# Will this change to a Trainium2 kernel pass its check?

The kernel runs 3 model parts in a row (bertb, ebf, cerebras) on the 8 cores of one Trainium2 chip. It is written with Tile and Bass and kept as a source tree under src/, which a build step joins into one file. The check builds it, runs it in the instruction-level simulator with the race detector on, and compares the outputs with a reference. The source before the change passes.

## The change

~~~diff
--- a/src/bertb/ffn.py
+++ b/src/bertb/ffn.py
@@ -1,5 +1,5 @@
 from src.bertb.config import LOC, WIDE
-from src.bertb.plan import ATT, B_DOWN, B_O
+from src.bertb.plan import ATT, B_DOWN, B_O, PE_VEC
 from src.common import stream
 from src.common.mm import accumulate, pair
 from src.common.types import ACT
@@ -11,10 +11,13 @@
         return [pair(k.arena, bank, 128)[:, b] for b in range(2)]
     return [k.arena.bank(bank, 64, 384, row0=64 * b) for b in range(2)]
 def pads(k, n):
-    k.nc.gpsimd.memset(k.t["rows1"][:], 0.0).then_inc(k.s.pool, 1)
+    k.nc.gpsimd.wait_ge(k.s.pe, PE_VEC)
     for name in ("recv", "x1T", "hidT"):
         k.nc.gpsimd.memset(k.t[name][:, :, LOC:], 0.0).then_inc(k.s.pool, 1)
-    return n._replace(pool=n.pool + 4)
+    return n._replace(pool=n.pool + 3)
+def zero_rows(k, n):
+    k.nc.gpsimd.memset(k.t["rows1"][:], 0.0).then_inc(k.s.pool, 1)
+    return n._replace(pool=n.pool + 1)
 def residual(k):
     nc, s, t = k.nc, k.s, k.t
     nc.tensor.wait_ge(s.first["own"], 64)
@@ -26,12 +29,12 @@
             part = slice(384 * b, 384 * b + 384)
             accumulate(nc, ps, [(t["ident"][0:rows, 0:m], t["own"][0:rows, i, part])], stop=False)
             accumulate(nc, ps, [(t["ones"][:, 0:m], t["rows0"][:, B_O + 384 * b : B_O + 384 * b + 384])], start=False, stop=False)
-def project(k, n):
+def project(k, n, pool):
     nc, s, t = k.nc, k.s, k.t
     wo = [k.u[f"bertb_wo{h}"] for h in range(2)]
     for w in wo:
         stream.arrived(nc.tensor, s, w)
-    nc.tensor.wait_ge(s.pool, n.pool)
+    nc.tensor.wait_ge(s.pool, pool)
     for i in ORDER:
         nc.tensor.wait_ge(s.rx["mix0b" if i == 0 else "mix0a"], 16)
         for r in range(8):
--- a/src/common/consts.py
+++ b/src/common/consts.py
@@ -18,7 +18,7 @@
         ],
     )
 def load_id(nc, s, t):
-    nc.gpsimd.dma_start(out=t["pid"][:], in_=bass.AP(nc.partition_id_tensor, 0, [[0, 128], [1, 1]])).then_inc(s.first["pid"], 16)
+    nc.sync.dma_start(out=t["pid"][:], in_=bass.AP(nc.partition_id_tensor, 0, [[0, 128], [1, 1]])).then_inc(s.first["pid"], 16)
 def emit(nc, s, n, t):
     nc.vector.memset(t["rows0"][:], 0.0).then_inc(s.dve, 1)
     nc.vector.memset(t["vec_rows"][:], 0.0).then_inc(s.dve, 1)
--- a/src/schedule.py
+++ b/src/schedule.py
@@ -40,9 +40,9 @@
             cerebras(k, n, pid)
         store(tc, outs, dram, t)
 def first_loads(k):
+    consts.load_id(k.nc, k.s, k.t)
     load.first_sync(k)
     load.first_act(k)
-    consts.load_id(k.nc, k.s, k.t)
 def bertb(k, pid):
     nc, s, t = k.nc, k.s, k.t
     n = consts.emit(nc, s, Counts(), t)
@@ -55,15 +55,17 @@
     stream.load(nc, s, [u for u in k.u.values() if u.after <= bertb_plan.PE_OUT])
     n = project.frames(k, n)
     n = project.emit(k, n)
+    n = ffn.pads(k, n)
     n = attend.emit(k, n)
     n = attend.send_segs(k, n)
     n = attend.send_rest(k, n)
-    n = ffn.pads(k, n)
+    padded = n.pool
+    n = ffn.zero_rows(k, n)
     load.late_sync(k)
     ebf_load.rows(k, n.pool)
     ffn.residual(k)
     n = vec.transpose(nc, s, n, k.arena, t["vec_rows"], t["ident"], t["vec"], 4)
-    n = ffn.project(k, n)
+    n = ffn.project(k, n, padded)
     stream.load(nc, s, [u for u in k.u.values() if bertb_plan.PE_OUT < u.after <= ebf_plan.PE_ATTEND])
     n = norms.norm_a(k, n)
     n = taps.gate(k, n)
~~~

## Review

The diff moves ffn.pads before attend.emit in src/schedule.py, splits off zero_rows, and moves the pid load to the sync queue. This read asks which calls surround these in src/schedule.py and in what order they are issued.

~~~text
$ cat -n src/schedule.py | sed -n '1,80p'
1	from contextlib import ExitStack
2	from src.bertb import attend, ffn, load, norms, output, project
3	from src.bertb import plan as bertb_plan
4	from src.cerebras import attend as cer_attend
5	from src.cerebras import fold
6	from src.cerebras import load as cer_load
7	from src.cerebras import mlp as cer_mlp
8	from src.cerebras import out as cer_out
9	from src.cerebras import output as cer_output
10	from src.cerebras import plan as cer_plan
11	from src.cerebras import project as cer_project
12	from src.common import arena as A
13	from src.common import consts, exchange, sems, stream, vec
14	from src.common.kernel import Kernel
15	from src.common.types import BF16, Counts
16	from src.ebf import attend as ebf_attend
17	from src.ebf import gate, hand, merge, mlp, norm_in, taps
18	from src.ebf import load as ebf_load
19	from src.ebf import output as ebf_output
20	from src.ebf import plan as ebf_plan
21	from src.ebf import project as ebf_project
22	def run(tc, ins, outs):
23	    nc = tc.nc
24	    with ExitStack() as stack:
25	        arena = A.Arena(nc, stack)
26	        t = consts.tensors(arena) | bertb_plan.tensors(arena) | ebf_plan.tensors(arena) | cer_plan.tensors(arena)
27	        shapes = {"y0": [1280, 768], "y1": [768, 768], "y1_all": [256, 768], "xpad": [264, 768], "pbpad": [12, ebf_plan.PB]}
28	        dram = {name: nc.dram_tensor(f"{name}_rows", shape, BF16) for name, shape in shapes.items()}
29	        k = Kernel(nc, sems.alloc(tc), t, {}, arena, ins, dram)
30	        done = {(k.s.done, 1): [dram["y0"][:]], (k.s.done, 2): [dram["y1"][:]], (k.s.done, 3): [t["y2_all0"][:]]}
31	        rest = done[k.s.done, 4] = [x[:] for name, x in t.items() if name != "y2_all0"] + [arena.psum[:]]
32	        rest += [dram[x][:] for x in ("y1_all", "xpad", "pbpad")]
33	        with tc.tile_critical(name="stack", done=done):
34	            first_loads(k)
35	            pid = nc.sync.partition_id()
36	            k.u.update(stream.place(arena, bertb_plan.units(ins) + ebf_plan.units(ins, dram["pbpad"], pid) + cer_plan.units(ins, pid)))
37	            rest += [u.tensor[:] for u in k.u.values()]
38	            n = bertb(k, pid)
39	            n = ebf(k, n, pid)
40	            cerebras(k, n, pid)
41	        store(tc, outs, dram, t)
42	def first_loads(k):
43	    load.first_sync(k)
44	    load.first_act(k)
45	    consts.load_id(k.nc, k.s, k.t)
46	def bertb(k, pid):
47	    nc, s, t = k.nc, k.s, k.t
48	    n = consts.emit(nc, s, Counts(), t)
49	    load.first_pool(k)
50	    load.rows_sync(k)
51	    load.own_sync(k, pid)
52	    vec.load(nc, s, k.ins, t["vec_rows"])
53	    cer_load.columns(k, pid)
54	    ebf_load.position_bias(k)
55	    stream.load(nc, s, [u for u in k.u.values() if u.after <= bertb_plan.PE_OUT])
56	    n = project.frames(k, n)
57	    n = project.emit(k, n)
58	    n = attend.emit(k, n)
59	    n = attend.send_segs(k, n)
60	    n = attend.send_rest(k, n)
61	    n = ffn.pads(k, n)
62	    load.late_sync(k)
63	    ebf_load.rows(k, n.pool)
64	    ffn.residual(k)
65	    n = vec.transpose(nc, s, n, k.arena, t["vec_rows"], t["ident"], t["vec"], 4)
66	    n = ffn.project(k, n)
67	    stream.load(nc, s, [u for u in k.u.values() if bertb_plan.PE_OUT < u.after <= ebf_plan.PE_ATTEND])
68	    n = norms.norm_a(k, n)
69	    n = taps.gate(k, n)
70	    n = taps.merge(k, n)
71	    before_up = n
72	    ffn.up(k, n)
73	    n = ffn.down(k, before_up)
74	    n = norms.norm_m1(k, n, bertb_plan.PE_DOWN + 1)
75	    return taps.select(k, n)
76	def ebf(k, n, pid):
77	    n = norm_in.emit(k, n)
78	    n = ebf_project.keys(k, n)
79	    n = ebf_project.values(k, n)
80	    ebf_project.send(k, n)
~~~

The order in src/schedule.py is project.frames, project.emit, attend.emit, send_segs, send_rest, then pads at line 61. The change raises the pool count by 3 before attend.emit. This read of src/bertb/attend.py asks which waits there use s.pool and n.pool, and whether constants are used instead.

~~~text
$ cat -n src/bertb/attend.py | sed -n '1,80p'
1	from src.bertb import project
2	from src.bertb.config import LOC, SEG0, T
3	from src.bertb.project import windows
4	from src.common import exchange
5	from src.common.mm import accumulate
6	from src.common.types import ACT, ALU, AX
7	CHUNKS = (("a", 1024, 256), ("a", 512, 512), ("b", 256, 480), ("a", 0, 512), ("b", 0, 256))
8	KEYS = ((0, 512), (512, 512), (1024, 256))
9	N_KEY = T // 128
10	N_UNIT = sum(-(-q // 128) for _, _, q in CHUNKS)
11	RING = 4
12	def units(c):
13	    _, q0, nq = CHUNKS[c]
14	    return [(q0 + u, min(128, nq - u)) for u in range(0, nq, 128)]
15	def unit0(c):
16	    return sum(len(units(i)) for i in range(c))
17	def mix_bank(c):
18	    return 7 - c % 2
19	def score(k, c, u, piece):
20	    nc, att = k.nc, k.s.att
21	    head, (q, m) = CHUNKS[c][0], units(c)[u]
22	    key, n = KEYS[piece]
23	    j = 3 * (unit0(c) + u) + piece
24	    ps = k.arena.bank(j % 3, m, n)
25	    pair = (k.t[f"q{head}"][:, q : q + m], k.t[f"k{head}"][:, key : key + n])
26	    accumulate(nc, ps, [pair], after=(att["mx"], j - 2) if j >= 3 else None).then_inc(att["sc"], 1)
27	    nc.vector.wait_ge(att["sc"], j + 1)
28	    nc.vector.tensor_reduce(k.t["pm"][0:m, j % 12 : j % 12 + 1], ps, AX.X, ALU.max).then_inc(att["mx"], 1)
29	def negate(k, c, u):
30	    nc, att = k.nc, k.s.att
31	    m, g = units(c)[u][1], unit0(c) + u
32	    nc.vector.wait_ge(att["mx"], 3 * g + 3)
33	    if g >= 8:
34	        nc.vector.wait_ge(att["rw"], g - 7)
35	    nc.vector.tensor_reduce(k.t["nm"][0:m, g % 8 : g % 8 + 1], k.t["pm"][0:m, 3 * g % 12 : 3 * g % 12 + 3], AX.X, ALU.max, negate=True).then_inc(att["nm"], 1)
36	def turn(k, c, u):
37	    nc, att = k.nc, k.s.att
38	    m, g = units(c)[u][1], unit0(c) + u
39	    nc.tensor.wait_ge(att["nm"], g + 1)
40	    if u == 0 and c >= 2:
41	        nc.tensor.wait_ge(att["mv"], c - 1)
42	    row = k.arena.bank(mix_bank(c), 1, m, 128 * u, row0=64)
43	    nc.tensor.matmul(row, k.t["nm"][0:m, g % 8 : g % 8 + 1], k.t["ident"][0:m, 0:m], start=True, stop=True).then_inc(att["rw"], 1)
44	def row_copy(k, c):
45	    head, q0, nq = CHUNKS[c]
46	    k.nc.scalar.wait_ge(k.s.att["rw"], unit0(c + 1))
47	    k.nc.scalar.copy(k.t[f"q{head}"][64:65, q0 : q0 + nq], k.arena.bank(mix_bank(c), 1, nq, row0=64)).then_inc(k.s.att["rc"], 1)
48	def turned(k, e):
49	    nc, att = k.nc, k.s.att
50	    c, i = e // N_KEY, e % N_KEY
51	    head, q0, nq = CHUNKS[c]
52	    if i == 0:
53	        nc.tensor.wait_ge(att["rc"], c + 1)
54	    keys, queries = k.t[f"k{head}"][:, 128 * i : 128 * i + 128], k.t[f"q{head}"][:, q0 : q0 + nq]
55	    accumulate(nc, k.arena.bank(3 + e % 3, 128, nq), [(keys, queries)], after=(att["ex"], e - 2) if e >= 3 else None).then_inc(att["st"], 1)
56	def exponential(k, c, i):
57	    nc, att = k.nc, k.s.att
58	    nq, e = CHUNKS[c][2], N_KEY * c + i
59	    nc.scalar.wait_ge(att["st"], e + 1)
60	    if e >= RING:
61	        nc.scalar.wait_ge(att["av"], e - RING + 1)
62	    nc.scalar.activation(out=k.t["pt"][:, e % RING, 0:nq], in_=k.arena.bank(3 + e % 3, 128, nq), func=ACT.Exp).then_inc(att["ex"], 1)
63	def product(k, c, i):
64	    nc, att = k.nc, k.s.att
65	    head, _, nq = CHUNKS[c]
66	    e = N_KEY * c + i
67	    values, exps = k.t["vab"][:, i, "ab".index(head), :], k.t["pt"][:, e % RING, 0:nq]
68	    accumulate(
69	        nc, k.arena.bank(mix_bank(c), 128, nq), [(values, exps)], start=i == 0, stop=i == N_KEY - 1, after=(att["ex"], e + 1)
70	    ).then_inc(att["av"], 1)
71	def log_sum(k, n, c):
72	    nc, s, att, t = k.nc, k.s, k.s.att, k.t
73	    nq = CHUNKS[c][2]
74	    nc.scalar.wait_ge(att["av"], N_KEY * (c + 1))
75	    if c:
76	        nc.scalar.wait_ge(att["mv"], c)
77	    nc.scalar.activation(out=t["rinv"][:, 0:nq], in_=k.arena.bank(mix_bank(c), 64, nq, row0=64), func=ACT.Ln).then_inc(s.act, 1)
78	def inverse(k, n, c):
79	    rinv = k.t["rinv"][:, 0 : CHUNKS[c][2]]
80	    k.nc.scalar.wait_ge(k.s.act, n.act + 2 * c + 1)
~~~

The diff shows that attend.emit, send_segs and send_rest all follow the new place of pads. This read takes lines 81 to 160 of src/bertb/attend.py and asks what gpsimd work and pool waits stand there.

~~~text
$ cat -n src/bertb/attend.py | sed -n '81,160p'
81	    k.nc.scalar.activation(out=rinv, in_=rinv, func=ACT.Exp, scale=-1.0).then_inc(k.s.act, 1)
82	def mix(k, n, c):
83	    nc, s, att, t = k.nc, k.s, k.s.att, k.t
84	    head, q0, nq = CHUNKS[c]
85	    num, rinv = k.arena.bank(mix_bank(c), 64, nq), t["rinv"][:, 0:nq]
86	    nc.vector.wait_ge(s.act, n.act + 2 * c + 2)
87	    if head == "a":
88	        if q0 == 0:
89	            nc.vector.wait_ge(s.pool, n.pool + 1)
90	        nc.vector.tensor_tensor(t["mixa"][:, q0 : q0 + nq], num, rinv, ALU.mult).then_inc(att["mv"], 1)
91	        return
92	    dve = n.dve + 2 * (c // 2 - 1)
93	    for half in range(2):
94	        nc.vector.tensor_scalar(t["kept"][:, half, 0:nq], rinv, t["par"][0:64, 1 - half : 2 - half], None, ALU.mult).then_inc(s.dve, 1)
95	    for half in range(2):
96	        nc.vector.wait_ge(s.dve, dve + 1 + half)
97	        out = t["send"][64:128]
98	        if q0 == 0:
99	            out, by = out[:, :, 32 * half : 32 * half + 32], lambda ap: ap.rearrange("p (r q) -> p r q", r=8)
100	        else:
101	            out = out[:, :, 64:].rearrange("p r (g q) -> p g r q", g=3)[:, :, :, 20 * half : 20 * half + 20]
102	            by = lambda ap: ap.rearrange("p (g r q) -> p g r q", g=3, r=8)
103	        op = nc.vector.tensor_tensor(out, by(num), by(t["kept"][:, half, 0:nq]), ALU.mult)
104	    op.then_inc(att["mv"], 1)
105	PIECES = [(c, u, piece) for c in range(len(CHUNKS)) for u in range(len(units(c))) for piece in range(3)]
106	EARLY = 12
107	def step(j):
108	    return (j - EARLY) * 25 // 30 if j < 42 else 26 + (j - 42) * 3 // 2
109	def ahead(c, i):
110	    out = [(score, *PIECES[j]) for j in range(EARLY, len(PIECES)) if step(j) == N_KEY * c + i]
111	    if i in (5, 6) and c + 1 < len(CHUNKS):
112	        u = len(units(c + 1))
113	        out += [(turn, c + 1, j) for j in range(u) if (j == u - 1) == (i == 6)]
114	    return out
115	def run(k, item):
116	    item[0](k, *item[1:])
117	    if item[0] is score and item[3] == 2:
118	        negate(k, *item[1:3])
119	def emit(k, n):
120	    nc, s = k.nc, k.s
121	    nc.tensor.wait_ge(s.act, n.act)
122	    nc.tensor.wait_ge(s.dve, n.dve)
123	    nc.tensor.wait_ge(s.pool, 12)
124	    nc.scalar.preload_act_table_set("natural_log_exp_and_others")
125	    nc.scalar.wait_ge(s.pe, n.pe)
126	    nc.vector.wait_ge(s.pe, n.pe)
127	    for edge in (slice(SEG0 - 4, SEG0), slice(T, T + 8)):
128	        nc.vector.memset(k.t["mixa"][:, edge], 0.0)
129	    for c in range(3):
130	        for piece in PIECES[4 * c : 4 * c + 4]:
131	            run(k, (score, *piece))
132	        project.values(k, n, c)
133	    turn(k, 0, 0)
134	    turn(k, 0, 1)
135	    row_copy(k, 0)
136	    n = project.half_of_b(k, n)
137	    nc.tensor.wait_ge(s.act, n.act + 3)
138	    n = n._replace(pe=n.pe + 3, act=n.act + 3)
139	    for e in range(3):
140	        turned(k, e)
141	    for c in range(len(CHUNKS)):
142	        for i in range(N_KEY):
143	            exponential(k, c, i)
144	            if i == 1 and c:
145	                log_sum(k, n, c - 1)
146	            if i == 3 and c:
147	                inverse(k, n, c - 1)
148	                mix(k, n, c - 1)
149	            for item in ahead(c, i):
150	                if item == (score, 2, 0, 0):
151	                    nc.tensor.wait_ge(s.dve, n.dve)
152	                run(k, item)
153	            if i == 6 and c + 1 < len(CHUNKS):
154	                row_copy(k, c + 1)
155	            product(k, c, i)
156	            if N_KEY * c + i + 3 < N_KEY * len(CHUNKS):
157	                turned(k, N_KEY * c + i + 3)
158	    log_sum(k, n, c)
159	    inverse(k, n, c)
160	    mix(k, n, c)
~~~

Two pool waits are printed in src/bertb/attend.py: line 123 waits for the constant 12, and line 89 waits for n.pool + 1 before mixa is written at q0 == 0. The rest of the file after line 160 was not shown. This read asks which gpsimd access line 89 guards and which counts send_segs and send_rest use.

~~~text
$ cat -n src/bertb/attend.py | sed -n '160,215p'
160	    mix(k, n, c)
161	    return n._replace(act=n.act + 2 * len(CHUNKS), dve=n.dve + 4)
162	def send_segs(k, n):
163	    nc, s, t = k.nc, k.s, k.t
164	    nc.gpsimd.wait_ge(s.att["mv"], 2)
165	    nc.gpsimd.wait_ge(s.pool, n.pool)
166	    segs = windows(t["mixa"], SEG0 - 4, 40).rearrange("p (g r) q -> p g r q", g=3)
167	    nc.gpsimd.tensor_copy(t["send"][0:64, :, 64:].rearrange("p r (g q) -> p g r q", g=3), segs).then_inc(s.pool, 1)
168	    nc.gpsimd.wait_ge(s.att["mv"], 3)
169	    nc.gpsimd.wait_ge(s.pool, n.pool + 1)
170	    scatter(k, slice(64, LOC), "mix0a")
171	    return n._replace(pool=n.pool + 1)
172	def send_rest(k, n):
173	    nc, s, t = k.nc, k.s, k.t
174	    nc.gpsimd.wait_ge(s.att["mv"], 4)
175	    nc.gpsimd.tensor_copy(t["send"][0:64, :, 0:64], t["mixa"][:, 0:SEG0].rearrange("p (r q) -> p r q", r=8)).then_inc(s.pool, 1)
176	    nc.gpsimd.wait_ge(s.att["mv"], 5)
177	    nc.gpsimd.wait_ge(s.pool, n.pool + 1)
178	    scatter(k, slice(0, 64), "mix0b")
179	    return n._replace(pool=n.pool + 1)
180	def scatter(k, cols, sem):
181	    exchange.scatter(k, k.t["recv"][:, :, cols], k.t["send"][:, :, cols], sem, "R p S f -> S p R f")
~~~

The lines printed so far do not show who else increments s.pool or waits on it, nor whether gpsimd stands in line ahead of pads. This grep over src/ asks for the places that name s.pool, n.pool or a pool field.

~~~text
$ grep -rnE 's\.pool|n\.pool|pool=|\.pool\b' src
src/ebf/norm_in.py:9:    norm.stats(nc, s, n.dve, n.pool, halves(x), t["stat"], LOC, 16, EPS, t["par"], shift=False)
src/ebf/norm_in.py:10:    norm.apply(nc, s, n.dve + 3, n.pool + 2, t["xhat"][:], x, t["stat"], LOC, 16)
src/ebf/norm_in.py:21:    return n._replace(dve=n.dve + 10, pool=n.pool + 2, act=n.act + 6, pe=n.pe + 2)
src/ebf/hand.py:13:    norm.stats(nc, s, n.dve, n.pool, halves(x), t["stat"], m, 0, EPS, t["par"], shift=False)
src/ebf/hand.py:14:    norm.apply(nc, s, n.dve + 3, n.pool + 2, t["xhat3"][:], x, t["stat"], m, 0)
src/ebf/hand.py:15:    return n._replace(dve=n.dve + 4, pool=n.pool + 2)
src/ebf/mlp.py:11:    norm.stats(nc, s, n.dve, n.pool, x, t["stat"], OWN, 0, EPS, t["par"], shift=False)
src/ebf/mlp.py:12:    norm.apply(nc, s, n.dve + 3, n.pool + 2, halves(t["xhat2"][:]), x, t["stat"], OWN, 0)
src/ebf/mlp.py:15:    return n._replace(dve=n.dve + 4, pool=n.pool + 2, act=n.act + 1)
src/ebf/project.py:33:    nc.tensor.wait_ge(s.pool, n.pool)
src/ebf/merge.py:62:    nc.tensor.wait_ge(s.pool, n.pool)
src/ebf/gate.py:29:    return n._replace(pe=n.pe + 26, act=n.act + 24, dve=n.dve + 5, pool=n.pool + 1)
src/ebf/gate.py:53:    nc.gpsimd.tensor_tensor(t["var_g"][:, 1:2], t["var_g"][:, 0:1], t["par"][0:LOC, 4:5], ALU.pow).then_inc(s.pool, 1)
src/ebf/gate.py:54:    nc.vector.wait_ge(s.pool, n.pool + 1)
src/ebf/taps.py:6:    k.nc.gpsimd.wait_ge(k.s.pool, n.pool)
src/ebf/taps.py:8:    k.nc.gpsimd.tensor_scalar(b_q, b_q, 0.125, None, ALU.mult).then_inc(k.s.pool, 1)
src/ebf/taps.py:10:    return n._replace(pool=n.pool + 13)
src/ebf/taps.py:13:    k.nc.gpsimd.tensor_scalar(mid, mid, 1.0, None, ALU.add).then_inc(k.s.pool, 1)
src/ebf/taps.py:14:    k.nc.gpsimd.wait_ge(k.s.pool, n.pool + 1)
src/ebf/taps.py:16:    return n._replace(pool=n.pool + 13)
src/ebf/taps.py:18:    k.nc.gpsimd.memset(k.t["ones_f"][:], 1.0).then_inc(k.s.pool, 1)
src/ebf/taps.py:20:        k.nc.gpsimd.memset(k.t[name][..., first:], 0.0).then_inc(k.s.pool, 1)
src/ebf/taps.py:21:    k.nc.gpsimd.wait_ge(k.s.pool, n.pool + 4)
src/ebf/taps.py:22:    k.nc.gpsimd.tensor_copy(k.t["sel"][:, 0:OWN].rearrange("p (g q) -> p g q", g=3), own(k.t["ident"][0:LOC, 0:LOC])).then_inc(k.s.pool, 1)
src/ebf/taps.py:23:    return n._replace(pool=n.pool + 5)
src/ebf/taps.py:25:    k.nc.gpsimd.wait_ge(k.s.pool, n.pool)
src/ebf/taps.py:26:    k.nc.gpsimd.memset(k.t["prob"][96:128], 0.0).then_inc(k.s.pool, 1)
src/ebf/taps.py:27:    k.nc.gpsimd.wait_ge(k.s.pool, n.pool + 1)
src/ebf/taps.py:28:    return n._replace(pool=n.pool + 1)
src/ebf/taps.py:32:        k.nc.gpsimd.memset(k.t[name][:, :, OWN:], 0.0).then_inc(k.s.pool, 1)
src/ebf/taps.py:33:    return n._replace(pool=n.pool + 2)
src/ebf/taps.py:39:        k.nc.gpsimd.tensor_tensor(t[out][:, c], eye, tap.unsqueeze(2).broadcast_to(shape), ALU.mult).then_inc(k.s.pool, 1)
src/ebf/attend.py:70:    k.nc.scalar.wait_ge(k.s.pool, n.pool)
src/ebf/load.py:10:    nc.sync.wait_ge(s.pool, pool)
src/schedule.py:63:    ebf_load.rows(k, n.pool)
src/common/norm.py:16:    nc.gpsimd.tensor_scalar(col(VAR), col(VAR), eps, None, ALU.add).then_inc(s.pool, 1)
src/common/norm.py:17:    nc.gpsimd.wait_ge(s.pool, pool + 1)
src/common/norm.py:18:    nc.gpsimd.tensor_tensor(col(RSTD), col(VAR), par[0:m, 4:5], ALU.pow).then_inc(s.pool, 1)
src/common/norm.py:21:    nc.gpsimd.wait_ge(s.pool, pool)
src/common/norm.py:22:    nc.gpsimd.tensor_scalar(col(SHIFT), col(MEAN), col(RSTD), -1.0, ALU.mult, ALU.mult).then_inc(s.pool, 1)
(92 lines in all)
~~~

Line 165 of src/bertb/attend.py makes gpsimd wait for n.pool before the segment copy, and line 89 waits for n.pool + 1, so both follow the count that pads now raises; the grep ran to 92 lines and was cut. Pads now first waits for PE_VEC on s.pe. This read asks where src/bertb/plan.py sets PE_VEC and where the padded tiles lie.

~~~text
$ cat -n src/bertb/plan.py | sed -n '1,80p'
1	from concourse import bass
2	from src.bertb.config import D, HALF, LOC, T, WIDE
3	from src.common import arena as A
4	from src.common.stream import Unit, by_chunks
5	from src.common.types import BF16, F32
6	PAD = T + 8
7	def tensors(arena):
8	    first = [
9	        ("xs", [128, 10, D], BF16, 0),
10	        ("xT", [128, 6, PAD], BF16, 15360),
11	        ("wkqv", [128, 3, 6, 192], BF16, 30816),
12	        ("ka", [128, T], BF16, 42336),
13	        ("kb", [128, T], BF16, 44896),
14	        ("qa", [128, T], BF16, 47456),
15	        ("qbn", [64, PAD], BF16, 50016),
16	        ("qb", [128, 8 * HALF], BF16, 52608),
17	        ("vab", [128, 10, 2, 128], BF16, 54080),
18	        ("recv", [128, 8, WIDE], BF16, 59200),
19	        ("rows0", [128, 2112], BF16, 62272),
20	        ("own", [120, 2, D], BF16, 67136),
21	        ("gm_bm", [120, 2, D], BF16, 70208),
22	        ("pm", [128, 12], F32, 73280),
23	        ("nm", [128, 16], BF16, 73344),
24	        ("y0a", [128, 384], BF16, 73568),
25	        ("y0b", [120, D], BF16, 75104),
26	    ]
27	    over_xs = [
28	        ("pt", [128, 4, 512], BF16, 0),
29	        ("mixa", [64, PAD], BF16, 4096),
30	        ("send", [128, 8, LOC], BF16, 6688),
31	        ("rinv", [64, 512], F32, 9632),
32	        ("kept", [64, 2, 480], F32, 11680),
33	    ]
34	    ffn = [
35	        ("zhat0", [128, 384], BF16, 15392),
36	        ("zhat1", [120, D], BF16, 16896),
37	        ("x1T", [128, 6, WIDE], BF16, 18432),
38	        ("hidT", [128, 24, WIDE], BF16, 20736),
39	        ("tmp0", [128, 384], F32, 15392),
40	        ("gm_bm0", [128, 2, 384], BF16, 33024),
41	        ("tmp1", [120, D], F32, 29952),
42	    ]
43	    return A.table(arena, A.WORK, A.END, first + over_xs + ffn)
44	PE_PROJECT, PE_ATTEND, PE_VEC, PE_OUT, PE_NORM, PE_UP, PE_DOWN, PE_END = 0, 16, 19, 22, 24, 28, 52, 57
45	ATT = {"sc": 48, "mx": 48, "nm": 16, "rw": 16, "rc": 5, "st": 50, "ex": 50, "av": 50, "mv": 5}
46	B_KQV, B_O, B_DOWN = 0, 576, 1344
47	def units(ins):
48	    wo, up, down = ins["bertb_w_o"], ins["bertb_w_up"], ins["bertb_w_down"]
49	    lo, hi = slice(0, 64), slice(64, 128)
50	    out = []
51	    for h in range(2):
52	        a = bass.AP(wo, 128 * h * D, [[D, 64], [192 * D, 4], [1, D]])
53	        b = bass.AP(wo, 64 * D, [[D, 64], [192 * D, 4], [1, D]])
54	        out.append(Unit(f"bertb_wo{h}", [128, 4, D], [(lo, a), (hi, b)], PE_NORM))
55	    for b in range(4):
56	        src = up[:, 768 * b : 768 * b + 768].rearrange("(k p) n -> p k n", p=128)
57	        out.append(Unit(f"bertb_up{b}", [128, 6, 768], by_chunks(src, 3), PE_UP + 6 * b + 6))
58	    for b in range(4):
59	        src = down[768 * b : 768 * b + 768, :].rearrange("(k p) n -> p k n", p=128)
60	        out.append(Unit(f"bertb_down{b}", [128, 6, D], by_chunks(src, 3), PE_DOWN + b + 2))
61	    return out
~~~

PE_VEC is 19 (src/bertb/plan.py line 44). With WIDE 192, taken from 20736 - 18432 = 2304 bytes = 6 x 192 x 2, x1T lies at 18432 and hidT at 20736, inside xT at 15360 to 30816. Hazards: an xT reader still live at pe 19; a pe 19 that needs gpsimd work behind pads (deadlock); pool counts; pid's queue. This read asks who reads xT and what reaches pe 19.

~~~text
$ cat -n src/bertb/project.py | sed -n '1,80p'
1	from concourse import bass
2	from src.bertb.config import HEAD, SEG0, T
3	from src.bertb.plan import B_KQV
4	from src.common.mm import accumulate
5	from src.common.types import ACT, ALU
6	CHUNKS = ((0, 512), (512, 512), (1024, 256))
7	SELECT = 8
8	def frames(k, n):
9	    nc, s, t = k.nc, k.s, k.t
10	    nc.gpsimd.wait_ge(s.pool, n.pool)
11	    for name in ("qa", "ka", "kb", "qb"):
12	        nc.gpsimd.memset(t[name][64:128, :], 0.0).then_inc(s.pool, 1)
13	    nc.gpsimd.wait_ge(s.pool, n.pool + 4)
14	    for head in range(2):
15	        nc.gpsimd.memset(t["vab"][:, :, head, HEAD:], 1.0).then_inc(s.pool, 1)
16	    nc.gpsimd.wait_ge(s.pool, n.pool + 6)
17	    for name in ("ka", "kb"):
18	        nc.gpsimd.memset(t[name][64:65, :], 1.0).then_inc(s.pool, 1)
19	    return n._replace(pool=n.pool + 8)
20	def select(k, n):
21	    nc, s, par = k.nc, k.s, k.t["par"]
22	    rows = k.t["rows0"][0:1, B_KQV : B_KQV + 576].rearrange("p (i c) -> p i c", i=3)
23	    nc.vector.wait_ge(s.first["row"], 48)
24	    nc.vector.wait_ge(s.dve, n.dve)
25	    for i, (w, p) in enumerate([(rows, 1)] + [(k.t["wkqv"][:, i], 128) for i in range(3)]):
26	        if i:
27	            nc.vector.wait_ge(s.first["w" + "kqv"[i - 1]], 16)
28	        nc.vector.tensor_scalar(w[:, :, 0:64], w[:, :, 0:64], par[0:p, 1:2], None, ALU.mult).then_inc(s.dve, 1)
29	        nc.vector.wait_ge(s.dve, n.dve + 2 * i + 1)
30	        nc.vector.scalar_tensor_tensor(w[:, :, 0:64], w[:, :, 128:192], par[0:p, 0:1], w[:, :, 0:64], ALU.mult, ALU.add).then_inc(s.dve, 1)
31	def transposes(k, n, lo, hi):
32	    nc, s, t = k.nc, k.s, k.t
33	    for i in range(lo, hi):
34	        bank = i % 4
35	        nc.tensor.wait_ge(s.first[f"x{i // 2}"], 16)
36	        if i >= 4:
37	            nc.tensor.wait_ge(s.act if i % 2 else s.dve, (n.act if i % 2 else n.dve) + evacs(i - 4))
38	        for c in range(6):
39	            op = nc.tensor.transpose(k.arena.bank16(bank, 128, 128, 128 * c), t["xs"][:, i, 128 * c : 128 * c + 128], t["ident"][:])
40	        op.then_inc(s.pe, 1)
41	        src = k.arena.bank16(bank, 128, 768).rearrange("p (c q) -> p c q", c=6)
42	        dst = t["xT"][:, :, 128 * i : 128 * i + 128]
43	        pe = n.pe + i + 2 * (i // 4) + 1
44	        if i % 2:
45	            nc.scalar.wait_ge(s.pe, pe)
46	            nc.scalar.copy(dst, src).then_inc(s.act, 1)
47	        else:
48	            nc.vector.wait_ge(s.pe, pe)
49	            nc.vector.tensor_copy(dst, src).then_inc(s.dve, 1)
50	def evacs(i):
51	    return i // 2 + 1 + 2 * (i // 4) + (SELECT if i % 2 == 0 and i >= 4 else 0)
52	def chunk(k, n, c):
53	    nc, s, t = k.nc, k.s, k.t
54	    lo, size = CHUNKS[c]
55	    done = min(4 * c + 4, 10)
56	    for j in range(2):
57	        g = 2 * c + j
58	        if c == 0:
59	            nc.tensor.wait_ge(s.dve, n.dve + 2 + 4 + 2 * j)
60	        if j == 0:
61	            nc.tensor.wait_ge(s.act, n.act + done // 2 + g)
62	            nc.tensor.wait_ge(s.dve, n.dve + done // 2 + g + (SELECT if c else 0))
63	        ps = k.arena.bank(4 + g % 4, 128, size)
64	        accumulate(nc, ps, [(t["wkqv"][:, j, i, 0:128], t["xT"][:, i, lo : lo + size]) for i in range(6)], stop=False)
65	        bias = t["rows0"][:, B_KQV + 192 * j : B_KQV + 192 * j + 128]
66	        accumulate(nc, ps, [(bias, t["ones"][:, 0:size])], start=False).then_inc(s.pe, 1)
67	        nc.vector.wait_ge(s.pe, n.pe + done + g + 1)
68	        nc.scalar.wait_ge(s.pe, n.pe + done + g + 1)
69	        a, b = (t["ka"], t["kb"]) if j == 0 else (t["qa"], t["qbn"])
70	        scale = 0.125 if j else 1.0
71	        nc.vector.tensor_scalar(a[0:64, lo : lo + size], ps[0:64], scale, None, ALU.mult).then_inc(s.dve, 1)
72	        nc.scalar.activation(out=b[0:64, lo : lo + size], in_=ps[64:128], func=ACT.Copy, scale=scale).then_inc(s.act, 1)
73	def emit(k, n):
74	    k.nc.tensor.wait_ge(k.s.pool, 4)
75	    for c in range(3):
76	        transposes(k, n, 4 * c, min(4 * c + 4, 10))
77	        if c == 0:
78	            select(k, n._replace(dve=n.dve + 2))
79	        chunk(k, n, c)
80	    return n._replace(pe=n.pe + 16, act=n.act + 11, dve=n.dve + 11 + SELECT)
~~~

In project.emit, the xT reads of chunk (line 64) end by pe count 16 (line 80). Lines 11 to 18 hold the gpsimd memsets of frames, with gpsimd waits on s.pool at lines 13 and 16; the remaining values and half_of_b, which src/bertb/attend.py calls at lines 132 and 136, are not printed. This read asks whether they use gpsimd, whether they read xT after their third pe increment, and what they wait for.

~~~text
$ cat -n src/bertb/project.py | sed -n '81,140p'
81	def values(k, n, c):
82	    nc, s, t = k.nc, k.s, k.t
83	    lo, size = CHUNKS[c]
84	    tiles = size // 128
85	    if c == 2:
86	        nc.tensor.wait_ge(s.act, n.act + 1)
87	    for i in range(tiles):
88	        ps = k.arena.bank(4 + c % 2, 128, 128, 128 * i)
89	        accumulate(nc, ps, [(t["xT"][:, j, lo + 128 * i : lo + 128 * i + 128], t["wkqv"][:, 2, j, 0:128]) for j in range(6)], stop=False)
90	        op = accumulate(nc, ps, [(t["ones"][:, 0:128], t["rows0"][:, B_KQV + 384 : B_KQV + 512])], start=False)
91	    op.then_inc(s.pe, 1)
92	    nc.scalar.wait_ge(s.pe, n.pe + c + 1)
93	    v = k.arena.bank(4 + c % 2, 128, size).rearrange("p (i h c) -> p i h c", i=tiles, h=2)
94	    nc.scalar.copy(t["vab"][:, 4 * c : 4 * c + tiles, :, 0:HEAD], v).then_inc(s.act, 1)
95	def half_of_b(k, n):
96	    nc, s, par = k.nc, k.s, k.t["par"]
97	    nc.vector.memset(k.t["qbn"][:, T:], 0.0).then_inc(s.dve, 1)
98	    nc.vector.wait_ge(s.act, n.act)
99	    nc.vector.wait_ge(s.dve, n.dve + 1)
100	    out = k.t["qb"][0:64, :]
101	    tokens = k.t["qbn"][:, 0:SEG0].rearrange("p (r q) -> p r q", r=8)
102	    parts = (
103	        (out[:, 0:256].rearrange("p (r q) -> p r q", r=8), lambda half: tokens[:, :, 32 * half : 32 * half + 32]),
104	        (out[:, 256:].rearrange("p (w q) -> p w q", w=24), lambda half: windows(k.t["qbn"], SEG0 - 4 + 20 * half, 20)),
105	    )
106	    for dst, src in parts:
107	        nc.vector.tensor_scalar(dst, src(0), par[0:64, 1:2], None, ALU.mult).then_inc(s.dve, 1)
108	    for i, (dst, src) in enumerate(parts):
109	        nc.vector.wait_ge(s.dve, n.dve + 2 + i)
110	        nc.vector.scalar_tensor_tensor(dst, src(1), par[0:64, 0:1], dst, ALU.mult, ALU.add).then_inc(s.dve, 1)
111	    return n._replace(dve=n.dve + 5)
112	def windows(tensor, first, width):
113	    rows, cols = tensor.shape
114	    return bass.AP(tensor, first, [[cols, rows], [32, 24], [1, width]])
~~~

The lines of src/bertb/project.py printed so far do not show what the pid load and the first pool increments are. The diff moves load_id to the sync queue in src/common/consts.py. This read asks who raises pool to 12 before attend.emit, who waits on s.first pid, and whether gpsimd holds work on it ahead of pads.

~~~text
$ cat -n src/common/consts.py | sed -n '1,60p'
1	from concourse import bass
2	from src.common import arena as A
3	from src.common.types import ALU, BF16, F32, U32
4	def tensors(arena):
5	    return A.table(
6	        arena, A.CONST, A.DIAG,
7	        [
8	            ("ident", [128, 128], BF16, 0),
9	            ("flip", [128, 128], BF16, 256),
10	            ("ones", [128, 512], BF16, 512),
11	            ("vec", [128, 384], F32, 1536),
12	            ("vec_rows", [128, 3, 128], BF16, 3072),
13	            ("par", [128, 8], F32, 3840),
14	            ("pid", [128, 1], U32, 3872),
15	            ("pid_f", [128, 1], F32, 3904),
16	            ("bit", [128, 1], U32, 3936),
17	            ("stat", [128, 32], F32, 3968),
18	        ],
19	    )
20	def load_id(nc, s, t):
21	    nc.gpsimd.dma_start(out=t["pid"][:], in_=bass.AP(nc.partition_id_tensor, 0, [[0, 128], [1, 1]])).then_inc(s.first["pid"], 16)
22	def emit(nc, s, n, t):
23	    nc.vector.memset(t["rows0"][:], 0.0).then_inc(s.dve, 1)
24	    nc.vector.memset(t["vec_rows"][:], 0.0).then_inc(s.dve, 1)
25	    nc.vector.memset(t["ones"][:], 1.0).then_inc(s.dve, 1)
26	    nc.vector.memset(t["par"][:, 4:5], -0.5).then_inc(s.dve, 1)
27	    nc.gpsimd.memset(t["ident"][:], 0.0).then_inc(s.pool, 1)
28	    nc.gpsimd.memset(t["flip"][:], 0.0).then_inc(s.pool, 1)
29	    nc.gpsimd.wait_ge(s.pool, n.pool + 2)
30	    for name, base, step, width in (("ident", 0, -1, 128), ("flip", -119, 1, 128)):
31	        nc.gpsimd.affine_select(
32	            out=t[name][:], in_=t[name][:], compare_op=ALU.not_equal, fill=1.0, base=base, pattern=[[step, width]], channel_multiplier=1
33	        ).then_inc(s.pool, 1)
34	    par, pid_f = t["par"], t["pid_f"]
35	    nc.vector.wait_ge(s.first["pid"], 16)
36	    nc.vector.tensor_copy(pid_f[:], t["pid"][:]).then_inc(s.dve, 1)
37	    nc.vector.tensor_scalar(t["bit"][:], t["pid"][:], 1, None, ALU.bitwise_and).then_inc(s.dve, 1)
38	    nc.vector.wait_ge(s.dve, n.dve + 6)
39	    nc.vector.tensor_scalar(par[:, 2:3], pid_f[:], 0.5, None, ALU.is_gt).then_inc(s.dve, 1)
40	    nc.vector.tensor_scalar(par[:, 3:4], pid_f[:], 6.5, None, ALU.is_lt).then_inc(s.dve, 1)
41	    nc.vector.tensor_copy(par[:, 0:1], t["bit"][:]).then_inc(s.dve, 1)
42	    nc.vector.wait_ge(s.dve, n.dve + 9)
43	    nc.vector.tensor_scalar(par[:, 1:2], par[:, 0:1], -1.0, 1.0, ALU.mult, ALU.add).then_inc(s.dve, 1)
44	    return n._replace(pool=n.pool + 4, dve=n.dve + 10)
~~~

The printed code answers: values and half_of_b hold no gpsimd work, and line 91 of src/bertb/project.py counts each xT group, so pe 17 to 19 end the xT reads; pool is 4 from consts.emit plus 8 from frames, 12 before pads, and vector alone was seen waiting for pid. This grep asks which lines touch recv, x1T, hidT, rows1, xT or pid, and which pool waits are constants.

~~~text
$ grep -rnE '"(recv|x1T|hidT|rows1|xT|pid)"|PE_VEC|s\.pool, ([2-9]|1[0-9])|first_sync|first_act|first_pool' src
src/ebf/mlp.py:48:        accumulate(nc, ps, [(t["ones"][:, 0:128], t["rows1"][:, B_DOWN + 384 * b : B_DOWN + 384 * b + 384])], start=False, stop=False)
src/ebf/project.py:37:        accumulate(nc, ps, [(t["ones"][:, 0:128], t["rows1"][:, B_V + 384 * b : B_V + 384 * b + 384])], stop=False)
src/ebf/merge.py:49:        accumulate(nc, ps, [(t["ones"][:, 0:128], t["rows1"][:, B_MERGE + 384 * b : B_MERGE + 384 * b + 384])], start=False, stop=False)
src/ebf/plan.py:28:            ("rows1", [128, 2304], BF16, 0),
src/ebf/load.py:12:        nc.sync.dma_start(out=k.t["rows1"][0:1, col : col + 768], in_=bass.AP(k.ins[name], 0, [[768, 1], [1, 768]])).then_inc(s.first["row1"], 16)
src/schedule.py:43:    load.first_sync(k)
src/schedule.py:44:    load.first_act(k)
src/schedule.py:49:    load.first_pool(k)
src/common/consts.py:14:            ("pid", [128, 1], U32, 3872),
src/common/consts.py:21:    nc.gpsimd.dma_start(out=t["pid"][:], in_=bass.AP(nc.partition_id_tensor, 0, [[0, 128], [1, 1]])).then_inc(s.first["pid"], 16)
src/common/consts.py:35:    nc.vector.wait_ge(s.first["pid"], 16)
src/common/consts.py:36:    nc.vector.tensor_copy(pid_f[:], t["pid"][:]).then_inc(s.dve, 1)
src/common/consts.py:37:    nc.vector.tensor_scalar(t["bit"][:], t["pid"][:], 1, None, ALU.bitwise_and).then_inc(s.dve, 1)
src/common/sems.py:17:FIRST = ("pid", "wk", "wq", "wv", "x0", "x1", "x2", "x3", "x4", "vec", "row", "rows0", "xpad", "own", "bcast", "bcast0", "pbpad", "row1", "row2", "vec2", "xs2", "ebf_bias0", "ebf_bias1")
src/bertb/project.py:42:        dst = t["xT"][:, :, 128 * i : 128 * i + 128]
src/bertb/project.py:64:        accumulate(nc, ps, [(t["wkqv"][:, j, i, 0:128], t["xT"][:, i, lo : lo + size]) for i in range(6)], stop=False)
src/bertb/project.py:74:    k.nc.tensor.wait_ge(k.s.pool, 4)
src/bertb/project.py:89:        accumulate(nc, ps, [(t["xT"][:, j, lo + 128 * i : lo + 128 * i + 128], t["wkqv"][:, 2, j, 0:128]) for j in range(6)], stop=False)
src/bertb/plan.py:10:        ("xT", [128, 6, PAD], BF16, 15360),
src/bertb/plan.py:18:        ("recv", [128, 8, WIDE], BF16, 59200),
src/bertb/plan.py:37:        ("x1T", [128, 6, WIDE], BF16, 18432),
src/bertb/plan.py:38:        ("hidT", [128, 24, WIDE], BF16, 20736),
src/bertb/plan.py:44:PE_PROJECT, PE_ATTEND, PE_VEC, PE_OUT, PE_NORM, PE_UP, PE_DOWN, PE_END = 0, 16, 19, 22, 24, 28, 52, 57
src/bertb/ffn.py:14:    k.nc.gpsimd.memset(k.t["rows1"][:], 0.0).then_inc(k.s.pool, 1)
src/bertb/ffn.py:15:    for name in ("recv", "x1T", "hidT"):
src/bertb/ffn.py:40:                op = accumulate(nc, ps, [(t["recv"][:, r, COLS[i]], w)], start=False, stop=r == 7)
src/bertb/ffn.py:53:        accumulate(nc, ps, [(weights(c), t["x1T"][:, c, 0:LOC]) for c in range(6)], after=free).then_inc(s.pe, 1)
src/bertb/ffn.py:56:        nc.scalar.activation(out=t["hidT"][:, h, 0:LOC], in_=ps, func=ACT.Gelu_apprx_tanh, bias=bias).then_inc(s.act, 1)
src/bertb/ffn.py:66:                accumulate(nc, ps[:, 128 * c : 128 * c + 128], [(t["x1T"][:, 3 * b + c, COLS[i]], t["ident"][:])], start=False, stop=False)
src/bertb/ffn.py:76:                op = accumulate(nc, ps, [(t["hidT"][:, h, COLS[i]], part)], start=False, stop=h == 23)
src/bertb/attend.py:123:    nc.tensor.wait_ge(s.pool, 12)
src/bertb/attend.py:181:    exchange.scatter(k, k.t["recv"][:, :, cols], k.t["send"][:, :, cols], sem, "R p S f -> S p R f")
src/bertb/load.py:4:def first_act(k):
src/bertb/load.py:8:def first_pool(k):
src/bertb/load.py:13:def first_sync(k):
src/bertb/norms.py:34:    outs = [t["x1T"][:, c, 64:184] for c in range(6)]
src/bertb/norms.py:51:                nc.vector.tensor_scalar(t["x1T"][:, chunk, 0:64], src, gain[chunk], bias[chunk], ALU.mult, ALU.add).then_inc(s.dve, 1)
~~~

The grep names recv, x1T and hidT pads against readers in src/bertb/ffn.py, shows the listed constant pool waits as 4 and 12, and places rows1 at offset 0 in src/ebf/plan.py line 28. It did not show tensor waits on row1. This read asks which tiles of src/ebf/plan.py share recv, x1T, hidT or rows1 bytes, and on what base.

~~~text
$ cat -n src/ebf/plan.py | sed -n '1,75p'
1	from concourse import bass
2	from src.bertb import plan as before
3	from src.common import arena as A
4	from src.common.stream import Unit, by_chunks
5	from src.common.types import BF16, F32
6	from src.ebf.config import D, LOC, MID, OWN
7	PE_NORM = before.PE_END
8	PE_KEYS = PE_NORM + 2
9	PE_VALUES = PE_KEYS + 6
10	PE_GATE = PE_VALUES + 2
11	PE_QUERIES = PE_GATE + 26
12	PE_SCALE = PE_QUERIES + 6
13	PE_ATTEND = PE_SCALE + 1
14	PE_PROJECT = PE_ATTEND + 7
15	PE_MERGE = PE_PROJECT + 8
16	PE_NORM_M = PE_MERGE + 4
17	PE_UP = PE_NORM_M + 3
18	PE_DOWN = PE_UP + 12
19	PE_HAND = PE_DOWN + 1
20	PE_END = PE_HAND + 2
21	B_V, B_MERGE, B_DOWN = 0, 768, 1536
22	PB = 1552
23	def tensors(arena):
24	    diagonals = A.table(arena, A.DIAG, A.WORK, [("dg7", [128, 12, 7, 128], BF16, 0), ("dg3", [128, 12, 3, 128], BF16, 21504)])
25	    return diagonals | A.table(
26	        arena, A.WORK, A.END,
27	        [
28	            ("rows1", [128, 2304], BF16, 0),
29	            ("mixn", [128, D], BF16, 4608),
30	            ("mixT1", [128, 6, LOC], BF16, 6144),
31	            ("aT", [128, 12, LOC], BF16, 9632),
32	            ("uT", [128, 12, LOC], BF16, 12512),
33	            ("cT", [128, 12, LOC], BF16, 15392),
34	            ("sq", [128, 12, LOC], BF16, 18272),
35	            ("mean_g", [128, LOC], F32, 21152),
36	            ("var_g", [LOC, 2], F32, 21632),
37	            ("diag_g", [LOC, LOC], F32, 27840),
38	            ("gated", [128, 12, MID], BF16, 22112),
39	            ("pairT", [128, 12, MID], BF16, 24576),
40	            ("mT", [128, 12, 128], BF16, 15392),
41	            ("ones_f", [128, 128], F32, 74592),
42	            ("prob", [128, 2, D], BF16, 29344),
43	            ("probT", [128, 2, 6, 128], BF16, 32416),
44	            ("key_all", [128, 8, 6, OWN], BF16, 35648),
45	            ("value_all", [128, 6, D], BF16, 44864),
46	            ("xhat", [LOC, D], BF16, 54080),
47	            ("haT", [128, 6, LOC], BF16, 55616),
48	            ("hgT", [128, 6, LOC], BF16, 57056),
49	            ("key_own", [128, 6, OWN], BF16, 58496),
50	            ("value_own", [OWN, D], BF16, 59648),
51	            ("qT", [128, 6, 128], BF16, 61184),
52	            ("x2", [OWN, D], BF16, 65792),
53	            ("xhat2", [OWN, D], BF16, 67328),
54	            ("h2T", [128, 6, OWN], BF16, 68864),
55	            ("hid1T", [128, 12, 128], BF16, 18464),
56	            ("y1", [OWN, D], BF16, 61184),
57	            ("hand_all", [128, 8, 6, 32], BF16, 62720),
58	            ("max_sum", [LOC, 24], F32, 28320),
59	            ("sel", [LOC, 128], BF16, 74336),
60	            ("ha_own", [128, 6, 128], BF16, 68672),
61	            ("xhat3", [32, D], BF16, 54080),
62	            ("hand_own", [128, 6, 32], BF16, 58496),
63	        ],
64	    )
65	def units(ins, pbpad, pid):
66	    w = lambda name, c0, c1: ins[f"ebf_w_{name}"][:, c0:c1].rearrange("(k p) n -> p k n", p=128)
67	    rows = lambda name, r0, r1: ins[f"ebf_w_{name}"][r0:r1, :].rearrange("(k p) n -> p k n", p=128)
68	    out = [
69	        Unit("ebf_k", [128, 6, D], by_chunks(w("k", 0, D), 3), PE_VALUES),
70	        Unit("ebf_v", [128, 6, D], by_chunks(w("v", 0, D), 3), PE_GATE),
71	    ]
72	    for b, done in ((2, 6), (3, 12), (0, 19), (1, 26)):
73	        out.append(Unit(f"ebf_in{b}", [128, 6, D], by_chunks(w("in", D * b, D * b + D), 3), PE_GATE + done))
74	    out.append(Unit("ebf_q", [128, 6, D], by_chunks(w("q", 0, D), 3), PE_SCALE))
75	    for b in range(2):
~~~

On the WORK base rows1 takes bytes 0 to 4608, over pt and mixa; ebf tiles lie over x1T and hidT too, but their writers were not printed here. project now waits for padded, one below n.pool. This grep asks which waits gpsimd holds before a later pool increment, who calls norm.stats, and whether the tensor engine waits for row1 before rows1 is read.

~~~text
$ grep -rnE 'gpsimd\.wait_ge|norm\.stats\(|first\["row1"\]|wait_ge\((k\.)?s\.pool, (n\.)?pool\)' src
src/ebf/output.py:4:    k.nc.gpsimd.wait_ge(k.s.dve, n.dve)
src/ebf/output.py:5:    k.nc.gpsimd.wait_ge(k.s.act, n.act)
src/ebf/norm_in.py:9:    norm.stats(nc, s, n.dve, n.pool, halves(x), t["stat"], LOC, 16, EPS, t["par"], shift=False)
src/ebf/hand.py:7:    nc.gpsimd.wait_ge(s.tx, 96)
src/ebf/hand.py:8:    nc.gpsimd.wait_ge(s.dve, n.dve)
src/ebf/hand.py:9:    nc.gpsimd.wait_ge(s.act, n.act)
src/ebf/hand.py:13:    norm.stats(nc, s, n.dve, n.pool, halves(x), t["stat"], m, 0, EPS, t["par"], shift=False)
src/ebf/hand.py:25:    nc.gpsimd.wait_ge(s.dve, n.dve + 1)
src/ebf/mlp.py:11:    norm.stats(nc, s, n.dve, n.pool, x, t["stat"], OWN, 0, EPS, t["par"], shift=False)
src/ebf/project.py:30:    nc.tensor.wait_ge(s.first["row1"], 48)
src/ebf/project.py:33:    nc.tensor.wait_ge(s.pool, n.pool)
src/ebf/project.py:46:    nc.gpsimd.wait_ge(s.tx, 32)
src/ebf/project.py:48:        nc.gpsimd.wait_ge(s.dve, n.dve - 3 + i)
src/ebf/project.py:49:        nc.gpsimd.wait_ge(s.act, n.act - 3 + 2 * i)
src/ebf/project.py:53:    nc.gpsimd.wait_ge(s.dve, n.dve)
src/ebf/project.py:54:    nc.gpsimd.wait_ge(s.act, n.act)
src/ebf/merge.py:62:    nc.tensor.wait_ge(s.pool, n.pool)
src/ebf/gate.py:52:    nc.gpsimd.wait_ge(s.dve, n.dve + 4)
src/ebf/taps.py:5:    k.nc.gpsimd.wait_ge(k.s.dve, n.dve)
src/ebf/taps.py:6:    k.nc.gpsimd.wait_ge(k.s.pool, n.pool)
src/ebf/taps.py:14:    k.nc.gpsimd.wait_ge(k.s.pool, n.pool + 1)
src/ebf/taps.py:21:    k.nc.gpsimd.wait_ge(k.s.pool, n.pool + 4)
src/ebf/taps.py:25:    k.nc.gpsimd.wait_ge(k.s.pool, n.pool)
src/ebf/taps.py:27:    k.nc.gpsimd.wait_ge(k.s.pool, n.pool + 1)
src/ebf/taps.py:30:    k.nc.gpsimd.wait_ge(k.s.dve, n.dve)
src/ebf/attend.py:70:    k.nc.scalar.wait_ge(k.s.pool, n.pool)
src/ebf/load.py:10:    nc.sync.wait_ge(s.pool, pool)
src/ebf/load.py:12:        nc.sync.dma_start(out=k.t["rows1"][0:1, col : col + 768], in_=bass.AP(k.ins[name], 0, [[768, 1], [1, 768]])).then_inc(s.first["row1"], 16)
src/common/norm.py:15:    nc.gpsimd.wait_ge(s.dve, dve)
src/common/norm.py:17:    nc.gpsimd.wait_ge(s.pool, pool + 1)
src/common/norm.py:21:    nc.gpsimd.wait_ge(s.pool, pool)
src/common/norm.py:26:    nc.vector.wait_ge(s.pool, pool)
src/common/consts.py:29:    nc.gpsimd.wait_ge(s.pool, n.pool + 2)
src/common/exchange.py:22:            k.nc.gpsimd.wait_ge(k.s.rx[sem], count * sum(engines(r) for r in range(N_CORE)))
src/common/exchange.py:26:        k.nc.gpsimd.wait_ge(k.s.sent, engines(arm.logical % N_CORE) * sends)
src/common/exchange.py:27:    k.nc.gpsimd.wait_ge(k.s.tx, ARRIVED * broadcasts)
src/cerebras/output.py:4:    k.nc.gpsimd.wait_ge(k.s.dve, n.dve)
src/cerebras/output.py:5:    k.nc.gpsimd.wait_ge(k.s.act, n.act)
src/cerebras/mlp.py:69:        nc.gpsimd.wait_ge(s.dve, n.dve + 2 * i + 2)
src/cerebras/mlp.py:70:        nc.gpsimd.wait_ge(s.act, n.act + 2 * i + 2)
(61 lines in all)
~~~

The grep shows src/ebf/project.py lines 30 and 33 waiting for row1 at 48 and for n.pool, and ebf/load.py line 10 holding the row DMA for pool; the list was cut at 40 of 61, so callers of norm.stats in src/bertb stay unshown. What remains is whether the weighed hazards leave any access or count unordered in the changed kernel.

## Verdict

1. The change issues the pads of recv, x1T and hidT before attend.emit, behind pe >= 19, leaves rows1 after send_rest, lowers project's pool wait by one, and moves the pid DMA to sync.
2. Weightiest: x1T and hidT lie inside xT (src/bertb/plan.py 10, 37, 38). Earlier, send_rest's mv wait stood ahead. Now, project.emit ends at pe 16 and values (src/bertb/project.py 89-91) adds three, each after its xT reads; 19 ends them. Closed.
3. Deadlock: values and half_of_b use no gpsimd, and attend.py 123 needs pool 12 = 4 (consts.py 44) + 8 (project.py 19), all issued before pads. Closed.
4. Counts: pads give 13 to 15; attend.py 165 waits for 15, the segment copy gives 16, and line 89 waits for n.pool + 1 = 16. The second copy gives 17, awaited at line 177 before zero_rows gives 18. project's 17 covers the pads. Closed.
5. rows1 overlaps pt and mixa, but zero_rows still follows send_rest; ebf/load.py 10 and ebf/project.py 30, 33 order its DMA and a reader. A later pool increment in src/bertb/norms.py was not read; it stays open.
6. pid keeps its semaphore and vector's wait (consts.py 35); it is issued first on sync. Restrictions on that queue were not read; open, likely harmless.

Forecast: passes.

## The check

~~~text
tile_stack_bertb_ebf_cerebras.py: 43 modules, 2059 lines
Relative error of output 0 in the simulator: 3.541e-03
Relative error of output 1 in the simulator: 5.658e-03
Relative error of output 2 in the simulator: 6.468e-03
1 passed
~~~

## What the pass rests on

The check passed, with output errors 3.541e-03, 5.658e-03 and 6.468e-03, but a pass does not show which wait carries it. In xT, counted from 15360, the first x1T pad starts at 18432 + 184 x 2 - 15360 = 3440 if LOC is 184 (src/bertb/norms.py line 34 ends there), so within live xT. Does the check fail when the PE_VEC wait is taken away?

The wait for pe >= PE_VEC in pads orders the gpsimd memsets of the x1T and hidT pads after the last tensor reads of xT, whose bytes they share, and so after the vector and scalar copies into xT that those reads wait for. Without it gpsimd reaches the memsets straight after frames, and no other printed wait orders them with the xT copies of src/bertb/project.py lines 46 and 49 or the matmuls of lines 64 and 89. The race detector should report two unordered accesses to those bytes.

~~~diff
--- a/src/bertb/ffn.py
+++ b/src/bertb/ffn.py
@@ -11,7 +11,6 @@
         return [pair(k.arena, bank, 128)[:, b] for b in range(2)]
     return [k.arena.bank(bank, 64, 384, row0=64 * b) for b in range(2)]
 def pads(k, n):
-    k.nc.gpsimd.wait_ge(k.s.pe, PE_VEC)
     for name in ("recv", "x1T", "hidT"):
         k.nc.gpsimd.memset(k.t[name][:, :, LOC:], 0.0).then_inc(k.s.pool, 1)
     return n._replace(pool=n.pool + 3)
~~~

Data race: the race detector likely raises RaceCondition between a gpsimd memset of the x1T or hidT pad and a vector or scalar copy into xT, or a tensor read of xT; no deadlock.

~~~text
tile_stack_bertb_ebf_cerebras.py: 43 modules, 2058 lines
E   concourse.bass_interp.WorkerRaceCondition: Worker process crashed during simulation: 1 (exit code 1), 2 (exit code 1), 3 (exit code 1), 4 (exit code 1), 5 (exit code 1), 6 (exit code 1), 7 (exit code 1), 8 (exit code 1)
E   Worker 1 raised bass_rust.RaceCondition: Serialization hazard (Pool instruction with Q7 core 0 writing SBUF partitions 64-79 then Pool instruction with Q7 core 4 writing SBUF partitions 64-79): the earlier instruction is Pool instruction #20 and engine Pool is only synchronized with Pool instructions through #18 when the current instruction issues; two Q7 cores both reading, or both writing, the same 16 SBUF partitions at the same time can corrupt data and hang the Pool engine (seen on trn2 hardware). Make the Pool engine wait for the earlier instruction's completion before it issues the current one.
E   Earlier instruction:
E   I-351 :  PL Memset out=[dt.bfloat16@timed_kernel/kb_108_set+81920:[[1280, 1], [1, 1280]]] mode=Const constant=16256  update:S[pool]++1 layer=timed_kernel
E   Current instruction:
E   I-540 :  PL Memset out=[dt.bfloat16@timed_kernel/recv_113_set+184:[[1536, 128], [192, 8], [1, 8]]] mode=Const constant=0  update:S[pool]++1 layer=timed_kernel
E   (The other workers' errors are in this exception's `raised`, and on stderr.)
1 failed
~~~

## Why

In src/bertb/ffn.py, pads waits for s.pe to reach PE_VEC, 19. The tensor engine gets there only after waiting for pool 12 (src/bertb/attend.py line 123), which the frames memsets complete, and after the xT reads of project.values. Without the wait, worker 1 raised RaceCondition: a Pool serialization hazard between the kb row memset (src/bertb/project.py line 18) and the recv pad memset, with Q7 cores 0 and 4 writing partitions 64-79. The run does not isolate the xT overlap.

The try's forecast slipped in looking only at xT bytes; the reported pair is two gpsimd memsets of different tensors.

In these runs, the recv pad memset held where a gpsimd wait placed it after the kb memset's completion, and failed where that wait was gone.

Read before the verdict: src/schedule.py:1-80, src/bertb/attend.py:1-80, src/bertb/attend.py:81-160, src/bertb/attend.py:160-215, src/bertb/plan.py:1-80, src/bertb/project.py:1-80, src/bertb/project.py:81-140, src/common/consts.py:1-60, src/ebf/plan.py:1-75.
